# Will this change to a Trainium2 kernel pass its check?

The kernel runs 3 model parts in a row (retnet, hunyuan, clip) on the 8 cores of one Trainium2 chip. It is written with Tile and Bass and kept as a source tree under src/, which a build step joins into one file. The check builds it, runs it in the instruction-level simulator with the race detector on, and compares the outputs with a reference. The source before the change passes.

## The change

~~~diff
--- a/src/common/matmul.py
+++ b/src/common/matmul.py
@@ -1,9 +1,10 @@
 from src.common.names import ALU
-def product(nc, out, pairs, opens=True, closes=True, **how):
+def product(nc, out, pairs, opens=True, closes=True, beside=(), **how):
     pairs = list(pairs)
     for i, (lhsT, rhs) in enumerate(pairs):
         first, last = opens and i == 0, closes and i == len(pairs) - 1
         done = nc.tensor.matmul(out, lhsT, rhs, start=first, stop=last, **how)
+        next(iter(beside), None)
     return done
 def accumulate(nc, slots):
     for out, lhsT, rhs, opens, last in slots:
--- a/src/hunyuan/layer.py
+++ b/src/hunyuan/layer.py
@@ -13,14 +13,14 @@
     prepare_up, residual_rows, split_gate, up_first, up_second,
 )
 from src.hunyuan.loads import load_attention, load_cross, load_down, load_ffn
-from src.hunyuan.mod import finish_mod, share_mod2, share_mod345
+from src.hunyuan.mod import finish_mod, part_mod2, share_mod2, share_mod345
 from src.hunyuan.oproj import o_group, residual_base, turn_mix
 from src.hunyuan.plan import ORDER_ATTENTION, ORDER_CROSS, ORDER_HEADS, ORDER_OUTPUT
 from src.hunyuan.qkv import alloc_qkv_phase, ln_apply, ln_stats, qk_turn, qkv_matmul, qkv_norm, turn_tiles
 from src.hunyuan.vectors import setup_constants, turn_head_vectors, turn_vectors
 STEPS = {
     "t": turn_tiles, "s": ln_stats, "a": ln_apply, "q": qkv_matmul, "n": qkv_norm, "k": qk_turn, "h": turn_head_vectors,
-    "mod": lambda L, i=345: share_mod2(L) if i == 2 else share_mod345(L), "e": first_max,
+    "part": lambda L, _: part_mod2(L), "mod": lambda L, i=345: share_mod2(L) if i == 2 else share_mod345(L), "e": first_max,
     "E": exp_scores, "V": weigh_values, "M": score_max, "R": max_row, "X": share_mix,
     "w": lambda L, n: L.warm_pe(n), "memT": text_turn,
     "kv": text_kv, "kn": text_norm, "vec": turn_vectors, "f": finish_mod, "base": residual_base, "mix": turn_mix,
--- a/src/hunyuan/mod.py
+++ b/src/hunyuan/mod.py
@@ -20,14 +20,22 @@
     split(nc, L.sil, t[:])
 def natural_log(L):
     L.nc.scalar.preload_act_table_set("natural_log_exp_and_others")
-@scoped
-def mod_matvec(L, pieces, cols, part):
+def mod_matmuls(L, pieces, cols, part, at_once=None):
     nc, n = L.nc, len(cols)
     ps = L.bank("mod", [128, len(pieces) * n, 2])
     for k, rows in ((0, 128), (1, 48)):
-        accumulate(nc, [(ps[:, i * n + j, :], w[k][:, c], L.sil[0:rows, k, :], i + j + k == 0, k == 1)
-                        for i, w in enumerate(pieces) for j, c in enumerate(cols)])
+        slots = [(ps[:, i * n + j, :], w[k][:, c], L.sil[0:rows, k, :], i + j + k == 0, k == 1)
+                 for i, w in enumerate(pieces) for j, c in enumerate(cols)]
+        step = at_once if at_once and k == 0 else len(slots)
+        for at in range(0, len(slots), step):
+            accumulate(nc, slots[at:at + step])
+            if step < len(slots):
+                yield
     nc.vector.tensor_reduce(part, ps[:], AX.X, ALU.add)
+@scoped
+def mod_matvec(L, pieces, cols, part):
+    for _ in mod_matmuls(L, pieces, cols, part):
+        pass
 def mod_finish(L, every, dst, bias):
     nc = L.nc
     nc.vector.tensor_reduce(dst, every.rearrange("p r t -> p t r"), AX.X, ALU.add)
@@ -36,16 +44,20 @@
     L.m01 = L.tile("m01", [128, 8, 2 * KT])
     L.part01 = L.tile("part01", [128, 2 * KT])
     L.mod01 = L.tile("mod01", [128, 2 * KT])
-def share_mod01(L, block):
-    mod_matvec(L, L.wm01, [slice(t, D, KT) for t in range(KT)], L.part01[:])
+def matmuls_mod01(L):
+    return mod_matmuls(L, L.wm01, [slice(t, D, KT) for t in range(KT)], L.part01[:], at_once=2)
+def share_mod01(L, block, matmuls):
+    for _ in matmuls:
+        pass
     block.broadcast(L.m01[:], L.part01[:], "m01", repeat="R p t -> S p R t")
 def finish_mod01(L):
     mod_finish(L, L.m01[:], L.mod01[:], L.b01[:].rearrange("p i t -> p (i t)"))
     L.nc.vector.tensor_scalar(L.mod01[:, KT:], L.mod01[:, KT:], 1.0, None, ALU.add)
+def part_mod2(L):
+    L.part2 = L.tile("part2", [128, KT])
+    mod_matvec(L, L.wm2, COLS[0:KT], L.part2[:])
 def share_mod2(L):
-    part = L.tile("part2", [128, KT])
-    mod_matvec(L, L.wm2, COLS[0:KT], part[:])
-    L.block.broadcast(L.m2[:], part[:], "m2", repeat="R p t -> S p R t")
+    L.block.broadcast(L.m2[:], L.part2[:], "m2", repeat="R p t -> S p R t")
 def share_mod345(L):
     part = L.tile("part345", [128, 3 * KT])
     mod_matvec(L, L.wm345, COLS, part[:])
--- a/src/hunyuan/plan.py
+++ b/src/hunyuan/plan.py
@@ -1,5 +1,5 @@
 ORDER_HEADS = """
-t01 D s2 a2 q0 Y4 s3 a3 n0 q1 Y5 stores t23 h n1 q2 k0 s4 a4 n2 q3 k1 s5 a5 n3 t45 own mod2 q4 k2 n4 q5 k3 n5
+t01 D s2 a2 q0 Y4 s3 a3 n0 q1 Y5 stores t23 h n1 q2 k0 s4 a4 n2 q3 k1 s5 a5 n3 part2 t45 own mod2 q4 k2 n4 q5 k3 n5
 e10 k4 k5
 """
 ORDER_ATTENTION = """
--- a/src/retnet/config.py
+++ b/src/retnet/config.py
@@ -42,6 +42,7 @@
     def __init__(self, program, ins, out):
         super().__init__(program, "retnet", ins, out, AREA_OF, ROTATING, ("w_o", "w_up", "w_down"))
         self.bank = Banks(self.arena, "retnet")
+        self.beside = ()
         for name in TILES.split():
             setattr(self, name, {})
 
--- a/src/retnet/ffn.py
+++ b/src/retnet/ffn.py
@@ -18,7 +18,7 @@
     for g in range(D // DV):
         cols = slice(g * DV, (g + 1) * DV)
         ps = L.bank("d_ps", [P, DV])
-        product(L.nc, ps[:], [(L.hidT[b][:, j, :], L.wdn.row(j)[:, cols]) for j in range(NE)])
+        product(L.nc, ps[:], [(L.hidT[b][:, j, :], L.wdn.row(j)[:, cols]) for j in range(NE)], beside=L.beside)
         L.nc.scalar.copy(L.part[b][:, cols], ps[:])
     to_owners = dict(rearrange="R p (S n) -> S p R n", sizes={"n": CW})
     L.ffn_block.broadcast(L.recv[b][:], L.part[b][:], f"part{b}", read=SENT, **to_owners)
--- a/src/retnet/plan.py
+++ b/src/retnet/plan.py
@@ -13,6 +13,6 @@
 qk5 gate4 M4 rope5 O0 v5 V5 X0 O1 s5 fade5 g5 G5 X1
 """
 ORDER_LAST_MIX = "pv5 ln5 o2 gate5 r2 T5"
-FFN_FIRST, FFN_SECOND, FFN_THIRD = "O3 X2 U0 X3", "O4 t0 U1 X4 O5", "X5 D0 t1 U2 D1 t2 Y0 U3 D2 t3 Y1"
+FFN_FIRST, FFN_SECOND, FFN_THIRD = "O3 X2 U0 X3", "O4 t0 U1 X4 O5", "t1 U2 D1 t2 Y0 U3 D2 t3 Y1"
 FFN_LAST = ("U4", "D3 t4 Y2"), ("U5", "D4 t5 Y3")
 
--- a/src/schedule.py
+++ b/src/schedule.py
@@ -9,7 +9,7 @@
 from src.clip.start import first_norm_rows
 from src.clip.vectors import spread_first_vectors
 from src.hunyuan.config import Layer as Hunyuan, RUN
-from src.hunyuan.mod import finish_mod01, mod01_tiles, natural_log, share_mod01, silu_cond
+from src.hunyuan.mod import finish_mod01, matmuls_mod01, mod01_tiles, natural_log, share_mod01, silu_cond
 from src.hunyuan.qkv import alloc_heads, ln_apply, ln_stats
 from src.retnet.ffn import parts_sent, rows_sent, store_rows
 from src.retnet.plan import FFN_FIRST, FFN_LAST, FFN_SECOND, FFN_THIRD
@@ -37,8 +37,11 @@
     silu_cond(h)
     retnet.feed_forward(r, FFN_SECOND)
     retnet.open_rows(r)
-    share_mod01(h, r.ffn_block)
     alloc_heads(h)
+    r.beside = matmuls_mod01(h)
+    retnet.feed_forward(r, "X5 D0")
+    share_mod01(h, r.ffn_block, r.beside)
+    r.beside = ()
     retnet.feed_forward(r, FFN_THIRD)
     hunyuan.prepare(h)
     h.x = [rows(r.rows[b][:]) for b in sorted(r.rows)]
~~~

## Review

The diff drops the scoped decorator from the generator mod_matmuls, takes its bank named mod lazily inside the down product, and moves alloc_heads and part2 earlier. Where are scoped, the banks, the arenas and the tiles part01, part2, m01, d_ps and mod defined or placed in src?

~~~text
$ grep -rnE 'def scoped|class Banks|class Arena|part01|part2|part345|m01|"mod"|\bmod\b|d_ps|alloc_heads|open_rows' src
src/retnet/layer.py:56:def open_rows(L):
src/retnet/ffn.py:20:        ps = L.bank("d_ps", [P, DV])
src/hunyuan/config.py:26:    "cond": "early", "b01": "early", "bqkv": "early", "sil": "early", "part01": "early",
src/hunyuan/config.py:27:    "hrows": "early", "m01": "m01", "mod01": "m01", "own": "own", "memx": "memx", "memT": "memT", "wckv": "w_ckv",
src/hunyuan/layer.py:16:from src.hunyuan.mod import finish_mod, share_mod2, share_mod345
src/hunyuan/layer.py:23:    "mod": lambda L, i=345: share_mod2(L) if i == 2 else share_mod345(L), "e": first_max,
src/hunyuan/plan.py:9:ORDER_OUTPUT = "kv0 kn0 kv1 kn1 mod gain share vec f21 base mix0 w3 mix1 gate o0 o1 o2"
src/hunyuan/mod.py:26:    ps = L.bank("mod", [128, len(pieces) * n, 2])
src/hunyuan/mod.py:36:    L.m01 = L.tile("m01", [128, 8, 2 * KT])
src/hunyuan/mod.py:37:    L.part01 = L.tile("part01", [128, 2 * KT])
src/hunyuan/mod.py:40:    mod_matvec(L, L.wm01, [slice(t, D, KT) for t in range(KT)], L.part01[:])
src/hunyuan/mod.py:41:    block.broadcast(L.m01[:], L.part01[:], "m01", repeat="R p t -> S p R t")
src/hunyuan/mod.py:43:    mod_finish(L, L.m01[:], L.mod01[:], L.b01[:].rearrange("p i t -> p (i t)"))
src/hunyuan/mod.py:46:    part = L.tile("part2", [128, KT])
src/hunyuan/mod.py:50:    part = L.tile("part345", [128, 3 * KT])
src/hunyuan/loads.py:32:    L.wm01, plan = plan_wmod(L, "mod01_", 0, 22 * 128, L.areas["w_mod01"], pieces=2)
src/hunyuan/loads.py:71:    L.wm345, mod = plan_wmod(L, "mod345_", 33 * 128, 33 * 128, L.areas["w_mod345"])
src/hunyuan/loads.py:73:    L.stream.later(chunks[:3] + L.wcq.loads("w_cq") + mod + chunks[3:])
src/hunyuan/qkv.py:80:def alloc_heads(L):
src/schedule.py:12:from src.hunyuan.mod import finish_mod01, mod01_tiles, natural_log, share_mod01, silu_cond
src/schedule.py:13:from src.hunyuan.qkv import alloc_heads, ln_apply, ln_stats
src/schedule.py:34:    retnet.open_ffn(r, [h.m01], ["m01"])
src/schedule.py:39:    retnet.open_rows(r)
src/schedule.py:41:    alloc_heads(h)
src/common/arena.py:9:class Arena:
src/common/arena.py:21:class Banks:
src/common/order.py:20:def scoped(fn):
src/common/memory.py:29:place("hunyuan", "hunyuan.text", memT=4096, w_ckv=5632, early=1920, m01=1024)
src/common/memory.py:54:        h.w_mod01 h.w_qkv h.early h.m01""",
src/common/memory.py:57:        h.m01 h.xn h.w_qkv h.heads h.hT h.early""",
src/common/memory.py:59:        fixed h.hT h.own h.heads h.memx h.m01 h.xn h.x h.w_qkv h.early h.w_mod2 h.w_ckv h.kept_a h.kept_b""",
src/common/memory.py:61:        fixed h.w_o_a h.own h.heads h.memx h.m01 h.w_o_b h.pt h.mix h.w_co_b h.memT h.w_ckv h.kept_a h.kept_b""",
src/common/memory.py:87:        "o_ps": "175767", "x1_ps": "532323", "u_ps": "454545", "hidT_ps": "111113", "d_ps": 5 * "0267" + "6734",
src/common/memory.py:91:        "cond": "5", "mod": "673", "heads": "7", "tp": "012", "qk": "34", "vv": "56", "tq": "7", "first_max": "012345012015",
~~~

The grep placed d_ps and mod bank digits in src/common/memory.py lines 87 and 91, the Banks class in src/common/arena.py line 21, and scoped in src/common/order.py line 20. How are the regions laid out phase by phase?

~~~text
$ cat -n src/common/memory.py | sed -n '1,80p'
1	END = 212832
2	AREAS = {"fixed": (0, 512)}
3	def place(layer, on, **sizes):
4	    at = AREAS[on][0] if isinstance(on, str) else on
5	    for name, size in sizes.items():
6	        AREAS[name if "." in name else f"{layer}.{name}"] = at, size
7	        at += size
8	place("retnet", 512, keep=20960)
9	place("retnet", 21504, w_o=16384, w_up=16384, landing=49152, small=2112, sends=5728, xts=24672, proj=56320, cycle=8192, attn=12288)
10	place("retnet", "retnet.landing", own_rows=1344, ga8=704, xown=22528, xr=16384, cs=3072, gap=3072, zero=1024, squares=1024)
11	place("retnet", "retnet.landing", part=24576, rows=24576)
12	place("retnet", "retnet.xts", xT=12288, xall=12384)
13	place("retnet", "retnet.xts", w_down=12288)
14	place("retnet", "retnet.proj", **{"hunyuan.w_mod01": 11264}, x1=4096)
15	place("retnet", 160512, recv=24576, tail=24704)
16	place("retnet", "retnet.sends", y=3072)
17	place("hunyuan", "retnet.keep", w_o_a=16896, own=4096)
18	place("hunyuan", "retnet.w_o", heads=11264, memx=4096, gap=512, hT=16896)
19	place("hunyuan", "retnet.w_o", gathered=16896, part=5632)
20	place("hunyuan", "hunyuan.part", w_o_b=14080, spare=1792)
21	place("hunyuan", "hunyuan.w_mod01", xn=11264)
22	place("hunyuan", "retnet.rows", x=24576)
23	place("hunyuan", "retnet.xall", w_qkv=11616)
24	place("hunyuan", "retnet.small", work=24640, middle=16896, text=13824, kept_a=32800, kept_b=21248)
25	place("hunyuan", "hunyuan.work", lead=8288, pt=13824, mix=2112)
26	place("hunyuan", "retnet.w_down", w_mod2=8288)
27	place("hunyuan", "hunyuan.work", cross=24640)
28	place("hunyuan", "hunyuan.work", t4=7168, xb=10688, u3=4608)
29	place("hunyuan", "hunyuan.text", memT=4096, w_ckv=5632, early=1920, m01=1024)
30	place("hunyuan", "hunyuan.text", second=13824)
31	place("hunyuan", "retnet.landing", w_cq=30976, w_co_a=16896)
32	place("hunyuan", "hunyuan.middle", w_co_b=14080)
33	place("hunyuan", "hunyuan.w_o_a", w_up=16896)
34	place("hunyuan", "hunyuan.middle", w_mod345=16896)
35	place("hunyuan", "hunyuan.w_cq", w_down=16896, gate=5632, hid=9216, recv=16896)
36	place("hunyuan", "hunyuan.gate", part_b=5632)
37	place("hunyuan", 8192, part_c=5632)
38	place("clip", "hunyuan.own", tokens_a=2816, **{"hunyuan.o_a": 1280})
39	place("clip", "hunyuan.w_up", xn=7680)
40	place("clip", "hunyuan.w_up", late=15744, **{"hunyuan.o_b": 1152})
41	place("clip", "hunyuan.gathered", h0=6400, hid=6400, x=3200)
42	place("clip", "hunyuan.part", hm=6400, mix=2048, own=5120)
43	place("clip", "hunyuan.spare", cols=1792)
44	place("clip", "hunyuan.w_down", w_up=25600, w_down=25600, smask=10240, pt=4096, y=7680, other=7680, probs=8960)
45	place("clip", "hunyuan.text", recv=9600, temp=4224)
46	place("clip", "hunyuan.kept_a", w_qkv=20480, masks=2560, rows=960, tokens_bc=7680, yall=15360, ha=6400)
47	place("clip", "clip.tokens_bc", w_o=7680)
48	STAGES = {
49	    "retnet start": """
50	        fixed r.keep r.w_o r.w_up r.own_rows r.ga8 r.xown r.xr r.cs r.gap r.zero r.squares r.xT r.xall r.proj r.cycle r.attn""",
51	    "retnet attention": "fixed r.keep r.w_o r.w_up r.landing r.small r.sends r.w_down r.xall r.proj r.cycle r.attn",
52	    "retnet ffn": """
53	        fixed r.keep r.w_o r.w_up r.landing r.small r.sends r.w_down r.x1 r.recv r.tail
54	        h.w_mod01 h.w_qkv h.early h.m01""",
55	    "retnet rows": """
56	        fixed r.keep r.part r.rows r.small r.y r.w_down r.x1 r.recv r.tail
57	        h.m01 h.xn h.w_qkv h.heads h.hT h.early""",
58	    "hunyuan heads": """
59	        fixed h.hT h.own h.heads h.memx h.m01 h.xn h.x h.w_qkv h.early h.w_mod2 h.w_ckv h.kept_a h.kept_b""",
60	    "hunyuan attention": """
61	        fixed h.w_o_a h.own h.heads h.memx h.m01 h.w_o_b h.pt h.mix h.w_co_b h.memT h.w_ckv h.kept_a h.kept_b""",
62	    "hunyuan cross": "fixed h.w_o_a h.w_o_b h.w_cq h.w_co_a h.w_co_b h.cross h.second h.kept_a h.kept_b h.gathered",
63	    "hunyuan up": """
64	        fixed h.w_up h.gathered h.part h.w_down h.gate h.hid h.recv h.t4 h.xb h.u3 h.second h.kept_b
65	        c.tokens_a c.w_qkv c.masks c.rows c.tokens_bc c.cols c.other""",
66	    "hunyuan down": """
67	        fixed h.part_c h.o_a h.o_b h.part h.w_down h.part_b h.hid h.recv h.t4 h.second h.kept_b
68	        c.tokens_a c.w_qkv c.masks c.rows c.tokens_bc c.cols c.other""",
69	    "clip start": """
70	        fixed h.o_a h.o_b c.xn c.tokens_a c.h0 c.hid c.x c.hm c.mix c.own c.cols c.other c.w_qkv c.masks c.rows
71	        c.tokens_bc c.yall c.ha""",
72	    "clip": """
73	        fixed h.o_a h.o_b c.late c.h0 c.hid c.x c.hm c.mix c.own c.cols c.w_up c.w_down c.other c.smask c.pt c.probs
74	        c.y c.recv c.temp c.w_qkv c.masks c.rows c.w_o c.yall c.ha""",
75	}
76	def check(stage, names):
77	    full = {"r": "retnet", "h": "hunyuan", "c": "clip"}
78	    spans = [(*AREAS[".".join(full.get(part, part) for part in name.split("."))], name) for name in names.split()]
79	    spans.sort()
80	    for (at, size, name), (start, _, other) in zip(spans, [*spans[1:], (END, 0, "the end")]):
~~~

The grep also showed the Arena class at line 9 and Banks at line 21 of src/common/arena.py. How does a bank named mod get its PSUM slot?

~~~text
$ cat -n src/common/arena.py | sed -n '1,70p'
1	from src.common.memory import AREAS, BANKS, END
2	from src.common.names import F32
3	BANK = 2048
4	def size_of(shape, dtype):
5	    size = 4 if dtype == F32 else 2
6	    for n in shape[1:]:
7	        size *= n
8	    return -(-size // 32) * 32
9	class Arena:
10	    def __init__(self, tc, stack):
11	        self.sbuf = stack.enter_context(tc.sbuf_pool(name="arena", bufs=1))
12	        self.psum = stack.enter_context(tc.psum_pool(name="banks", bufs=1))
13	        self.serial = 0
14	    def at(self, name, shape, dtype, offset):
15	        assert offset + size_of(shape, dtype) <= END, name
16	        self.serial += 1
17	        return self.sbuf.tile(shape, dtype, name=f"{name}_{self.serial}", offset=offset)
18	    def bank(self, name, shape, dtype, b):
19	        self.serial += 1
20	        return self.psum.tile(shape, dtype, name=f"{name}_{self.serial}", offset=BANK * b)
21	class Banks:
22	    def __init__(self, arena, layer):
23	        self.arena, self.plan = arena, BANKS[layer]
24	        self.taken = dict.fromkeys(self.plan, 0)
25	    def __call__(self, name, shape, dtype=F32):
26	        k, self.taken[name] = self.taken[name], self.taken[name] + 1
27	        return self.arena.bank(name, shape, dtype, int(self.plan[name][k % len(self.plan[name])]))
28	class GivenBanks(Banks):
29	    given = ()
30	    def __call__(self, name, shape, dtype=F32):
31	        b, *self.given = self.given
32	        assert str(b) in self.plan[name], name
33	        return self.arena.bank(name, shape, dtype, b)
34	class Ring:
35	    def __init__(self, arena, name, first, size, n, shape, dtype):
36	        self.arena, self.name, self.first, self.size, self.n = arena, name, first, size, n
37	        self.shape, self.dtype, self.turn = shape, dtype, 0
38	    def next(self, shape=None, dtype=None):
39	        shape, dtype = shape or self.shape, dtype or self.dtype
40	        assert size_of(shape, dtype) <= self.size, self.name
41	        k, self.turn = self.turn, (self.turn + 1) % self.n
42	        return self.arena.at(self.name, shape, dtype, self.first + k * self.size)
43	class Area:
44	    def __init__(self, arena, name):
45	        self.arena, self.name = arena, name
46	        self.start, self.size = AREAS[name]
47	        self.used, self.rings = 0, {}
48	    def take(self, name, size, at=None):
49	        if at is None:
50	            at, self.used = self.used, self.used + size
51	        assert at + size <= self.size, (self.name, name, at, size, self.size)
52	        return self.start + at
53	    def tile(self, name, shape, dtype, at=None):
54	        return self.arena.at(name, shape, dtype, self.take(name, size_of(shape, dtype), at))
55	    def ring(self, name, shape, dtype, n, at=None, room=None):
56	        size = room or size_of(shape, dtype)
57	        return Ring(self.arena, name, self.take(name, n * size, at), size, n, shape, dtype)
58	    def turn(self, name, shape, dtype, n=2, room=None):
59	        if name not in self.rings:
60	            self.rings[name] = self.ring(name, shape, dtype, n, room=room)
61	        return self.rings[name].next(shape, dtype)
~~~

Lines 9-27 of src/common/arena.py show that each bank call takes the next digit and places a fresh PSUM tile at 2048 times it; the mod plan begins with 6 and d_ps begins 0267, so the third d_ps tile of D0 meets the mod bank. Hazards: this bank clash, the SBUF slot of part2, and the m01 send order. How many products does one d_ps group hold?

~~~text
$ cat -n src/retnet/ffn.py | sed -n '1,60p'
1	from src.common.handover import rows_to_all, store
2	from src.common.matmul import add_up, product
3	from src.common.names import ACT, ALU, BF, CORES, P
4	from src.retnet.attn import turn_rows
5	from src.retnet.config import CW, D, DV, KD, NB, NE, NJ, SENT
6	def up_proj(L, b):
7	    L.u_ps[b] = L.bank("u_ps", [P, DV])
8	    x1 = lambda c, j: L.x1r[b][:, c, j * P:(j + 1) * P].bitcast(BF)
9	    pairs = [(x1(*divmod(k, NJ)), L.wup.row(k)) for k in range(KD)]
10	    product(L.nc, L.u_ps[b][:], pairs)
11	def gelu(L, b):
12	    L.hid[b] = L.scratch("hid", [P, DV], BF)
13	    L.nc.scalar.activation(L.hid[b][:], L.u_ps[b][:], ACT.Gelu_apprx_tanh, scale=L.rs2[b][:])
14	def turn_hid(L, b):
15	    L.hidT[b] = turn_rows(L, L.hid[b], "hidT")
16	def down_proj(L, b):
17	    L.part[b] = L.scratch("part", [P, D], BF)
18	    for g in range(D // DV):
19	        cols = slice(g * DV, (g + 1) * DV)
20	        ps = L.bank("d_ps", [P, DV])
21	        product(L.nc, ps[:], [(L.hidT[b][:, j, :], L.wdn.row(j)[:, cols]) for j in range(NE)])
22	        L.nc.scalar.copy(L.part[b][:, cols], ps[:])
23	    to_owners = dict(rearrange="R p (S n) -> S p R n", sizes={"n": CW})
24	    L.ffn_block.broadcast(L.recv[b][:], L.part[b][:], f"part{b}", read=SENT, **to_owners)
25	def parts_sent(L):
26	    L.ffn_block.wait_reads(SENT, NB, L.part.values())
27	def add_parts(L, b):
28	    nc, r = L.nc, L.recv[b]
29	    if b < NB - 2:
30	        t = L.scratch("total", [P, CORES // 2, CW])
31	        nc.vector.tensor_tensor(out=t[:], in0=r[:, 0:4, :], in1=r[:, 4:8, :], op=ALU.add)
32	        nc.vector.tensor_tensor(out=t[:, 0:2, :], in0=t[:, 0:2, :], in1=t[:, 2:4, :], op=ALU.add)
33	        nc.vector.tensor_tensor(out=t[:, 0, :], in0=t[:, 0, :], in1=t[:, 1, :], op=ALU.add)
34	        total = t[:, 0, :]
35	    else:
36	        ps = L.bank("sum_ps", [P, CW])
37	        add_up(nc, ps[:], L.ident, [r[:, i, :] for i in range(CORES)])
38	        total = ps[:]
39	    nc.vector.tensor_tensor(out=L.ys[:, b, :], in0=total, in1=L.x1[b][:], op=ALU.add)
40	def hand_rows(L, b):
41	    rows_to_all(L.rows_block, L.rows[b], L.ys[:, b, :], f"row{b}", read=SENT)
42	def rows_sent(L):
43	    L.rows_block.wait_reads(SENT, NB, [L.ys])
44	def store_rows(L, b):
45	    out = L.out[b * P:(b + 1) * P, :].rearrange("t (c d) -> t c d", c=CORES)
46	    store(L.program, L.nc.sync, out, L.rows[b][:])
~~~

The bank reading left open how many steps each generator run takes and how long bank 6 stays with the mod tile. Which values do NE, DV, D and KT hold, and where are COLS, feed_forward and ROTATING defined in src?

~~~text
$ grep -rnE '\bNE\b.*=|\bDV\b.*=|^D\b.*=|^D,|\bKT\b.*= |^P\b.*=|ROTATING|def feed_forward|def open_ffn|def tile\(|COLS =|beside|def broadcast|scoped|"early"|mod2|tile_critical|ffn_block' src
src/retnet/config.py:4:T, D, H, DV = 768, 2048, 8, 512
src/retnet/config.py:9:NE = DV // P
src/retnet/config.py:34:ROTATING = {
src/retnet/config.py:43:        super().__init__(program, "retnet", ins, out, AREA_OF, ROTATING, ("w_o", "w_up", "w_down"))
src/retnet/layer.py:48:def open_ffn(L, landing, slots):
src/retnet/layer.py:54:    L.ffn_block = L.exchange.open(landing, slots, stream="ffn")
src/retnet/layer.py:61:def feed_forward(L, order):
src/retnet/ffn.py:24:    L.ffn_block.broadcast(L.recv[b][:], L.part[b][:], f"part{b}", read=SENT, **to_owners)
src/retnet/ffn.py:26:    L.ffn_block.wait_reads(SENT, NB, L.part.values())
src/retnet/loads.py:50:    bulk, early = ([start_load(L, n, lane) for n in names.split()] for lane, names in (("bulk", LOADS), ("early", LOADS_EARLY)))
src/retnet/out.py:25:    block = L.mix_block if b in EARLY else L.ffn_block
src/hunyuan/cross.py:4:from src.common.order import scoped
src/hunyuan/cross.py:8:@scoped
src/hunyuan/cross.py:17:@scoped
src/hunyuan/cross.py:27:@scoped
src/hunyuan/cross.py:30:@scoped
src/hunyuan/cross.py:50:@scoped
src/hunyuan/cross.py:67:@scoped
src/hunyuan/cross.py:75:@scoped
src/hunyuan/cross.py:92:@scoped
src/hunyuan/cross.py:99:@scoped
src/hunyuan/cross.py:107:@scoped
src/hunyuan/cross.py:114:@scoped
src/hunyuan/config.py:6:KT = D // 128
src/hunyuan/config.py:26:    "cond": "early", "b01": "early", "bqkv": "early", "sil": "early", "part01": "early",
src/hunyuan/config.py:27:    "hrows": "early", "m01": "m01", "mod01": "m01", "own": "own", "memx": "memx", "memT": "memT", "wckv": "w_ckv",
src/hunyuan/config.py:35:ROTATING = {
src/hunyuan/config.py:41:PLACED = "w_o_a w_o_b w_mod01 w_mod2 w_mod345 w_qkv w_cq w_co_a w_co_b w_up w_down o_a o_b"
src/hunyuan/config.py:44:        super().__init__(program, "hunyuan", ins, out, AREA_OF, ROTATING, PLACED.split())
src/hunyuan/layer.py:16:from src.hunyuan.mod import finish_mod, share_mod2, share_mod345
src/hunyuan/layer.py:23:    "mod": lambda L, i=345: share_mod2(L) if i == 2 else share_mod345(L), "e": first_max,
src/hunyuan/attn.py:3:from src.common.order import scoped
src/hunyuan/attn.py:17:@scoped
src/hunyuan/plan.py:2:t01 D s2 a2 q0 Y4 s3 a3 n0 q1 Y5 stores t23 h n1 q2 k0 s4 a4 n2 q3 k1 s5 a5 n3 t45 own mod2 q4 k2 n4 q5 k3 n5
src/hunyuan/vectors.py:2:from src.common.order import scoped
src/hunyuan/vectors.py:12:@scoped
src/hunyuan/vectors.py:22:@scoped
src/hunyuan/mod.py:3:from src.common.order import scoped
src/hunyuan/mod.py:5:COLS = [slice(128 * j, 128 * j + 128) for j in range(3 * KT)]
src/hunyuan/mod.py:6:@scoped
(87 lines in all)
~~~

NE is 512 // 128 = 4, and D // DV is 2048 // 512 = 4, if P is 128 as its use suggests. That gives 16 generator steps in D0, while the mod matmuls need 12, so the third d_ps group meets a live mod tile. Is the mod digit string with first digit 6 in the hunyuan plan?

~~~text
$ cat -n src/common/memory.py | sed -n '76,100p'
76	def check(stage, names):
77	    full = {"r": "retnet", "h": "hunyuan", "c": "clip"}
78	    spans = [(*AREAS[".".join(full.get(part, part) for part in name.split("."))], name) for name in names.split()]
79	    spans.sort()
80	    for (at, size, name), (start, _, other) in zip(spans, [*spans[1:], (END, 0, "the end")]):
81	        assert at % 32 == 0 and at + size <= start, (stage, name, other)
82	for item in STAGES.items():
83	    check(*item)
84	BANKS = {
85	    "retnet": {
86	        "v_ps": "076000", "g_ps": "543226", "qk_ps": "212613", "st_ps": "27175724", "mix_ps": "045341", "mixT_ps": "534660",
87	        "o_ps": "175767", "x1_ps": "532323", "u_ps": "454545", "hidT_ps": "111113", "d_ps": 5 * "0267" + "6734",
88	        "sum_ps": "7",
89	    },
90	    "hunyuan": {
91	        "cond": "5", "mod": "673", "heads": "7", "tp": "012", "qk": "34", "vv": "56", "tq": "7", "first_max": "012345012015",
92	        "s": "01", "st": "24", "row": "7", "pv": "6", "warm": "6724", "memT": "01", "kv": "45", "kT": "6", "vectors": "6",
93	        "own": "12", "mixT": "3", "acc": "012", "cq": "01", "css": "2", "cs": "34730147", "ctp": "5", "cpv": "6", "m2T": "2",
94	        "co": "017", "mean": "3", "gate": "56", "var": "4", "bup": "7", "up": "012345", "x2": "67", "dn": "012345", "sum": "0",
95	    },
96	    "clip": {"t": "12", "mm": "345", "s": "67"},
97	}
~~~

The bank object at src/common/arena.py line 20 calls psum.tile with an explicit offset, and the grep left the release rule open. Which lines of the library decide how a tile placed at an offset over an older live tile waits for or releases it?

~~~text
$ grep -rnE 'offset.*overlap|overlap|releas|def tile\(|deadlock|use.after' lib/concourse/tile.py
(library or docs, not printed)
~~~

The earlier grep put scoped at line 20 of src/common/order.py, and the changed matmuls_mod01 goes without it. What does scoped do to the tiles made inside a function?

~~~text
$ cat -n src/common/order.py | sed -n '1,60p'
1	from concourse import mybir
2	def after(tc, later, earlier, reason):
3	    info = mybir.DependencyInfo(mybir.DependencyClass.Sync, mybir.DependencyReason.DATA)
4	    tc.add_manual_dep(later.ins, earlier.ins.name, info, reason=reason)
5	def beside(tc, later, earlier, reason):
6	    tc.declare_no_dep(later.ins, earlier.ins, reason=reason)
7	def seen_by(engine, tiles):
8	    return engine.keepalive_nop([engine.lower_ap(t[:]) for t in tiles])
9	def open_gate(gate, tile, engine):
10	    engine.keepalive_nop([engine.lower_ap(tile)]).then_inc(gate, 1)
11	def run_words(layer, order, steps):
12	    for word in order.split():
13	        name = word.rstrip("0123456789")
14	        steps[name](layer, *map(int, word[len(name):]))
15	def chain(*steps):
16	    def all_of_them(layer, *at):
17	        for step in steps:
18	            step(layer, *at)
19	    return all_of_them
20	def scoped(fn):
21	    def run(layer, *args, **kw):
22	        tag = fn.__name__ + "_".join(str(a) for a in args if isinstance(a, (int, str)))
23	        with layer.nc.named_scope(tag):
24	            return fn(layer, *args, **kw)
25	    return run
~~~

The scoped decorator only opens a named scope, so its loss frees or holds no memory; mod takes 6 first, and D0 takes 0, 2, 6, 7. The library grep named lib/concourse/tile.py line 2724 and the pool alloc and release text at 2735. Does a new tile wait for the old one's last traced use?

~~~text
$ cat -n lib/concourse/tile.py | sed -n '2705,2775p'
(library or docs, not printed)
~~~

The release rule for a tile placed by offset still has to be found, because it decides what the third d_ps tile over the live mod tile in bank 6 means. Which pages of docs describe the slot wait, the release and the order of instructions on an engine?

~~~text
$ grep -rnE 'offset=|same offset|overlapping tile|slot.*(wait|free|releas)|releas.*(slot|tile)|program order|deadlock|cycle|last use|stale|dead tile' docs
(library or docs, not printed)
~~~

The result named line 167 of docs/SKILL.md as a pointer on tiles placed by offset and on a scheduler-chosen order. Which lines of the library state what a tile placed at an offset does when an earlier tile on the same bytes is still used later in the trace?

~~~text
$ grep -rnE 'same bytes|placed tile|at an offset|``offset``|offset=N|still (live|used|in use)|used after|after its release|older tile|earlier tile|manual_schedule|slot (is|was) (freed|released)|waits for (the )?release' lib/concourse
(library or docs, not printed)
~~~

Those lines gave no rule; they pointed to lib/concourse/tile_rust.pyi, line 667, for manual_schedule. The rule still decides bank 6. Which lines of that stub tell how a tile with an offset meets an earlier tile, when a slot is released, and whether the scheduler keeps traced order?

~~~text
$ grep -rnE 'offset.*(tile|pool)|tile.*offset|overlap|releas|deadlock|program order|trace order|traced order|reorder|priority' lib/concourse/tile_rust.pyi
(library or docs, not printed)
~~~

The stub says a priority picks among ready instructions; it gave no rule for an offset tile over one still used later. Bank 6 is therefore likely decided by a release wait, and part2 and the m01 send order stay open. Does the check report a cycle of waits, and on which tiles?

## Verdict

1. The diff turns the mod01 matmuls into a generator advanced once after each matmul of D0, so the mod tile and the d_ps tiles are now live together. Before, share_mod01 ran whole, ahead of FFN_THIRD.
2. The step count: retnet/config.py gives DV = 512, D = 2048 and NE = DV // P; with P = 128, likely, that is 4 groups of 4 matmuls. The mod01 slots are 2 pieces by KT = 11 columns, 22; by twos they take 11 steps, and step 12 issues the second half and the tensor_reduce. Steps 9 to 12 fall in the third group.
3. The banks: memory.py line 91 starts mod at 6; line 87 gives D0 the digits 0, 2, 6, 7. Banks.__call__ places each tile at 2048 times its digit, with no other guard. The third d_ps tile is thus made on bank 6 while mod matmuls and the reduction are still to be traced.
4. The weightiest risk: the third d_ps tile likely waits for the release of the mod tile, whose last users are traced after it, and the later mod matmuls likely wait behind that tile in turn. This likely comes out as a cycle.
5. Losing scoped only loses a named scope (order.py lines 20-25).
6. Open: the place of part2, and the m01 broadcast now after that of part0 on ffn_block; both weigh less.

Forecast: deadlock.

## The check

~~~text
tile_stack_retnet_hunyuan_clip_b.py: 50 modules, 3030 lines
E   concourse.bass_interp.DeadlockException: Deadlock detected!
E   Tile d_ps_272_1851 (needed by I-1852, InstMatmult from src/common/matmul.py:6) is waiting for a slot of tag 'offset=12288 bytes=2048 bufs=1 align_bytes=32' of pool 'banks' (bufs=1); all of that tag's slots are held by mod_270_1824.
E   If the tiles on a line above must be live at the same time, raise bufs= for their tag or give some of them another tag.
E   If tiles on the same bytes must be live at the same time, give one of them other bytes, for example with offset= or a larger ring window.
Core 0 deadlocked waiting for tile slot d_ps_272_1851 (space=PSUM, bytes=262144, tag=Some("offset=12288 bytes=2048 bufs=1 align_bytes=32_banks_98")) in I-1852
(cores stuck: [0]; every core's waits and its program are in check.log)
1 failed
~~~

## Finding the cause

The check answered the question of the cycle: d_ps_272_1851 waits for offset 12288, bank 6 of 2048 bytes, held by mod_270_1824. The earlier grep put open_ffn, open_rows and feed_forward at lines 48 to 61 of src/retnet/layer.py. Which steps do the words X, D, t and U call there?

~~~text
$ cat -n src/retnet/layer.py | sed -n '1,75p'
1	from src.common.exchange import numbered
2	from src.common.names import BF, CORES, P, U16
3	from src.common.order import chain, run_words
4	from src.common.weights import Tiled, standing
5	from src.retnet.attn import fade_scores, norm_gate, norm_stats, scores, share_mix, turn_mix, values
6	from src.retnet.config import CW, EARLY, H, Layer, NB, NE, NJ, SENT
7	from src.retnet.ffn import add_parts, down_proj, gelu, hand_rows, turn_hid, up_proj
8	from src.retnet.loads import load_weights, start_tiles
9	from src.retnet.out import out_proj, residual, second_rms, send_x1
10	from src.retnet.plan import ORDER_ATTN, ORDER_FFN, ORDER_LAST_MIX
11	from src.retnet.proj import evac_g, evac_v, g_proj, qk_quarter, rope, v_proj
12	from src.retnet.startup import startup
13	from src.retnet.tables import later_factors, row_stats, setup_fade, setup_gap
14	STEPS = {
15	    "f": later_factors, "W": load_weights,
16	    **{f"q{q}": qk_quarter(n) for n, q in enumerate("abcd")}, "qk": chain(*map(qk_quarter, range(4))), "v": v_proj,
17	    "g": g_proj, "rope": rope, "V": evac_v, "G": evac_g, "s": scores, "fade": fade_scores, "pv": values,
18	    "ln": norm_stats, "gate": norm_gate, "M": chain(turn_mix, share_mix), "T": turn_mix, "m": share_mix,
19	    "o": out_proj, "r": residual, "O": chain(out_proj, residual), "X": send_x1,
20	    "U": chain(second_rms, up_proj, gelu), "t": turn_hid, "D": down_proj, "Y": chain(add_parts, hand_rows),
21	}
22	def start(program, ins, out):
23	    L = Layer(program, ins, out)
24	    L.wo = Tiled(ins["w_o"], standing("wo", L.areas["w_o"]), inner=NE)
25	    L.wup = Tiled(ins["w_up"], standing("wup", L.areas["w_up"]), inner=NJ)
26	    setup_gap(L)
27	    start_tiles(L)
28	    startup(L)
29	    L.stream.hold(L.nc.gpsimd, "v7")
30	    block = L.exchange.open_first([L.xall], "xT")
31	    L.stream.hold(L.nc.gpsimd, "q1")
32	    L.sent_xt = block.broadcast(L.xall[:], L.xown[:], "xT")
33	    row_stats(L)
34	    setup_fade(L)
35	    return L
36	def x1_landing(L, name, blocks):
37	    for b in blocks:
38	        L.x1r[b] = L.tile(name, [P, CORES, NJ * P + 2], U16)
39	    return [L.x1r[b] for b in blocks]
40	def attention(L):
41	    for b in range(NB):
42	        L.mr[b] = L.tile("mr", [P, H, NE, P], BF)
43	    landing = [*L.mr.values(), *x1_landing(L, "x1r", EARLY)]
44	    L.mix_block = L.exchange.open(landing, numbered(mix=NB, x1_=len(EARLY)), stream="mix")
45	    run_words(L, ORDER_ATTN, STEPS)
46	def last_mix(L):
47	    run_words(L, ORDER_LAST_MIX, STEPS)
48	def open_ffn(L, landing, slots):
49	    later = range(len(EARLY), NB)
50	    for b in range(NB):
51	        L.recv[b] = L.tile("recv", [P, CORES, CW], BF)
52	    landing = [*x1_landing(L, "x1r_late", later), *L.recv.values(), *landing]
53	    slots = [f"x1_{b}" for b in later] + numbered(part=NB) + [SENT] + slots
54	    L.ffn_block = L.exchange.open(landing, slots, stream="ffn")
55	    share_mix(L, NB - 1)
56	def open_rows(L):
57	    L.ys = L.tile("ys", [P, NB, CW], BF)
58	    for b in range(NB):
59	        L.rows[b] = L.tile("rows", [P, CORES, CW], BF)
60	    L.rows_block = L.exchange.open([*L.rows.values()], numbered(row=NB) + [SENT], stream="rows")
61	def feed_forward(L, order):
62	    run_words(L, order, STEPS)
~~~

A first digit for mod outside 0, 2, 6 and 7 would keep clear of all d_ps tiles of D0. The retnet plan has x1_ps, u_ps, hidT_ps, o_ps and sum_ps beside d_ps. Which lines of src take each of these banks?

~~~text
$ grep -rnE 'bank\(|GivenBanks|mod_matvec|mod_matmuls|_ps\[' src
src/retnet/proj.py:12:            L.qk_ps[b] = L.bank("qk_ps", [P, 4, P])
src/retnet/proj.py:14:        product(L.nc, L.qk_ps[b][:, group, :], [(w.row(k)[:, group % 2::2], xt(L, b, k)) for k in range(KD)])
src/retnet/proj.py:18:        ps = getattr(L, banks)[b] = L.bank(banks, [P, DV], F32)
src/retnet/proj.py:24:    ps = L.qk_ps[b][:].rearrange("p (a s) t -> p s a t", s=2)
src/retnet/proj.py:35:    L.nc.scalar.activation(L.V[b][:], L.v_ps[b][:], ACT.Copy, scale=L.rv[:, b:b + 1])
src/retnet/proj.py:38:    L.nc.scalar.activation(L.sg[b][:], L.g_ps[b][:], ACT.Silu, scale=L.rs[:, b:b + 1])
src/retnet/startup.py:12:        self.v, self.g = ([L.bank(n, [P, DV]) for _ in FIRST] for n in ("v_ps", "g_ps"))
src/retnet/startup.py:13:        self.qk = [L.bank("qk_ps", [P, 4, P]) for _ in range(2)]
src/retnet/attn.py:6:    L.st_ps[b] = [L.bank("st_ps", [P, 4, P]) for _ in range(0, b + 1, 4)]
src/retnet/attn.py:8:        out = L.st_ps[b][d // 4][:, d % 4, :]
src/retnet/attn.py:12:    for i, ps in enumerate(L.st_ps[b]):
src/retnet/attn.py:19:    L.mix_ps[b] = L.bank("mix_ps", [P, DV])
src/retnet/attn.py:20:    product(L.nc, L.mix_ps[b][:], [(L.pT[b][:, d, :], L.V[b - d][:]) for d in range(b + 1)])
src/retnet/attn.py:25:    row_moments(nc, L.mix_ps[b][:], stats[:], mv[:])
src/retnet/attn.py:36:    nc.scalar.activation(mix[:], L.mix_ps[b][:], ACT.Identity, scale=rstd[:], bias=shift[:])
src/retnet/attn.py:39:    ps = L.bank(name + "_ps", [P, NE, P], BF)
src/retnet/ffn.py:7:    L.u_ps[b] = L.bank("u_ps", [P, DV])
src/retnet/ffn.py:10:    product(L.nc, L.u_ps[b][:], pairs)
src/retnet/ffn.py:13:    L.nc.scalar.activation(L.hid[b][:], L.u_ps[b][:], ACT.Gelu_apprx_tanh, scale=L.rs2[b][:])
src/retnet/ffn.py:20:        ps = L.bank("d_ps", [P, DV])
src/retnet/ffn.py:36:        ps = L.bank("sum_ps", [P, CW])
src/retnet/out.py:6:    L.o_ps[b] = L.bank("o_ps", [P, CW])
src/retnet/out.py:7:    product(L.nc, L.o_ps[b][:], [(L.mr[b][:, h, j, :], L.wo.row(h * NE + j)) for h in range(H) for j in range(NE)])
src/retnet/out.py:11:    nc.vector.tensor_tensor(out=L.x1b[b][:], in0=L.o_ps[b][:], in1=L.xs[:, b, :], op=ALU.add)
src/retnet/out.py:13:    nc.vector.tensor_tensor(out=L.x1[b][:], in0=L.o_ps[b][:], in1=L.xs[:, b, :], op=ALU.add)
src/retnet/out.py:19:    ps = L.bank("x1_ps", [P, NJ, P], BF)
src/hunyuan/cross.py:13:        tp = L.bank("memT", [128, 4, 256], BF)
src/hunyuan/cross.py:20:    kv = L.bank("kv", [128, 2, SL])
src/hunyuan/cross.py:33:    tq = L.bank("kT", [128, 2, 2, 128], BF)
src/hunyuan/cross.py:53:    acc = L.bank("cq", [128, 4, OWN])
src/hunyuan/cross.py:71:    ss = L.bank("css", [OWN, 4])
src/hunyuan/cross.py:81:        s = L.bank("cs", [OWN, 2, M_TXT])
src/hunyuan/cross.py:95:    tp = L.bank("ctp", [128, 8, OWN], BF)
src/hunyuan/cross.py:102:    pv = L.bank("cpv", [OWN, 4, E + 1])
src/hunyuan/cross.py:111:    tp = L.bank("m2T", [128, 8, OWN], BF)
src/hunyuan/cross.py:118:        L.co = [L.bank("co", [128, 4, OWN]) for _ in range(3)]
src/hunyuan/config.py:47:        warm(self.nc, self.bank("warm", [128, 512])[:], self.wide[:, 0:128], self.wide[:], n)
src/hunyuan/attn.py:14:    s = L.bank(bank, [128, 512])[:, 0:keys.stop - keys.start]
src/hunyuan/attn.py:24:    row = L.bank("row", [128, 384])
src/hunyuan/attn.py:35:    st = L.bank("st", [128, 2, 512])
(90 lines in all)
~~~

The message names mod_270_1824 as the holder and I-1852 as the waiting InstMatmult; the log may list what else waits. Which lines of check.log speak of what another instruction waits for?

~~~text
$ grep -rnE 'mod_270|d_ps_27|waiting for|held by' check.log
3:Core 0, ins I-1853, InstMatmult from src/common/matmul.py:11 deadlocked waiting for instruction I-1852, InstMatmult from src/common/matmul.py:6 to start in instruction I-1853
4:Core 0, ins I-1854, InstMatmult from src/common/matmul.py:11 deadlocked waiting for instruction I-1853, InstMatmult from src/common/matmul.py:11 to start in instruction I-1854
5:Core 0, ins I-1855, InstMatmult from src/common/matmul.py:6 deadlocked waiting for instruction I-1852, InstMatmult from src/common/matmul.py:6 to start in instruction I-1855
6:Core 0, ins I-1855, InstMatmult from src/common/matmul.py:6 deadlocked waiting for instruction I-1854, InstMatmult from src/common/matmul.py:11 to start in instruction I-1855
7:Core 0, ins I-1856, InstMatmult from src/common/matmul.py:11 deadlocked waiting for instruction I-1854, InstMatmult from src/common/matmul.py:11 to start in instruction I-1856
8:Core 0, ins I-1856, InstMatmult from src/common/matmul.py:11 deadlocked waiting for instruction I-1853, InstMatmult from src/common/matmul.py:11 to start in instruction I-1856
9:Core 0, ins I-1856, InstMatmult from src/common/matmul.py:11 deadlocked waiting for instruction I-1855, InstMatmult from src/common/matmul.py:6 to start in instruction I-1856
10:Core 0, ins I-1857, InstMatmult from src/common/matmul.py:11 deadlocked waiting for instruction I-1854, InstMatmult from src/common/matmul.py:11 to start in instruction I-1857
11:Core 0, ins I-1857, InstMatmult from src/common/matmul.py:11 deadlocked waiting for instruction I-1856, InstMatmult from src/common/matmul.py:11 to start in instruction I-1857
12:Core 0, ins I-1857, InstMatmult from src/common/matmul.py:11 deadlocked waiting for instruction I-1853, InstMatmult from src/common/matmul.py:11 to start in instruction I-1857
13:Core 0, ins I-1858, InstMatmult from src/common/matmul.py:6 deadlocked waiting for instruction I-1857, InstMatmult from src/common/matmul.py:11 to start in instruction I-1858
14:Core 0, ins I-1858, InstMatmult from src/common/matmul.py:6 deadlocked waiting for instruction I-1855, InstMatmult from src/common/matmul.py:6 to start in instruction I-1858
15:Core 0, ins I-1859, InstMatmult from src/common/matmul.py:11 deadlocked waiting for instruction I-1857, InstMatmult from src/common/matmul.py:11 to start in instruction I-1859
16:Core 0, ins I-1859, InstMatmult from src/common/matmul.py:11 deadlocked waiting for instruction I-1854, InstMatmult from src/common/matmul.py:11 to start in instruction I-1859
17:Core 0, ins I-1859, InstMatmult from src/common/matmul.py:11 deadlocked waiting for instruction I-1856, InstMatmult from src/common/matmul.py:11 to start in instruction I-1859
18:Core 0, ins I-1859, InstMatmult from src/common/matmul.py:11 deadlocked waiting for instruction I-1853, InstMatmult from src/common/matmul.py:11 to start in instruction I-1859
[cut]
~~~

The log shows I-1853 waiting for I-1852 to start and the listed matmuls after it waiting for earlier ones, so these matmuls keep traced order. The x1_ps tiles are taken at src/retnet/out.py line 19, u_ps at src/retnet/ffn.py line 7. Does the word X hold a bank past its own step, and what reads it?

~~~text
$ cat -n src/retnet/out.py | sed -n '1,50p'
1	from src.common.matmul import product, turn
2	from src.common.names import ACT, ALU, AX, BF, F32, P, U16
3	from src.common.norm import mean_square, rsqrt_pow
4	from src.retnet.config import CW, D, EARLY, EPS_RMS, H, NE, NJ
5	def out_proj(L, b):
6	    L.o_ps[b] = L.bank("o_ps", [P, CW])
7	    product(L.nc, L.o_ps[b][:], [(L.mr[b][:, h, j, :], L.wo.row(h * NE + j)) for h in range(H) for j in range(NE)])
8	def residual(L, b):
9	    nc = L.nc
10	    L.x1b[b] = L.scratch("x1b", [P, CW], BF)
11	    nc.vector.tensor_tensor(out=L.x1b[b][:], in0=L.o_ps[b][:], in1=L.xs[:, b, :], op=ALU.add)
12	    L.x1[b] = L.tile("x1" if b in EARLY else "x1_late", [P, CW])
13	    nc.vector.tensor_tensor(out=L.x1[b][:], in0=L.o_ps[b][:], in1=L.xs[:, b, :], op=ALU.add)
14	    L.x1s[b] = L.scratch("x1s", [P, NJ * P + 2], U16)
15	    junk = L.scratch("x1junk", [P, CW], BF)
16	    nc.scalar.activation(junk[:], L.x1[b][:], ACT.Square, accum_out=L.x1s[b][:, NJ * P:].bitcast(F32))
17	def send_x1(L, b):
18	    nc = L.nc
19	    ps = L.bank("x1_ps", [P, NJ, P], BF)
20	    turn(nc, ps, [L.x1b[b][:, j::NJ] for j in range(NJ)], L.ident)
21	    nc.vector.tensor_tensor(
22	        out=L.x1s[b][:, 0:NJ * P].bitcast(BF).rearrange("p (j t) -> p j t", t=P), in0=ps[:],
23	        in1=L.gmT.unsqueeze(2).to_broadcast([P, NJ, P]), op=ALU.mult,
24	    )
25	    block = L.mix_block if b in EARLY else L.ffn_block
26	    block.broadcast(L.x1r[b][:], L.x1s[b][:], f"x1_{b}")
27	def second_rms(L, b):
28	    nc = L.nc
29	    ss, mse, L.rs2[b] = (L.scratch(n, [P, 1]) for n in ("ss2", "mse2", "rs2"))
30	    sums = L.x1r[b][:, :, NJ * P:].bitcast(F32).rearrange("p c o -> p (c o)")
31	    nc.vector.reduce_sum(out=ss[:], in_=sums, axis=AX.X)
32	    mean_square(nc, mse[:], ss[:], D, EPS_RMS)
33	    rsqrt_pow(nc, L.rs2[b][:], mse[:], L.neghalf[:])
~~~

A second point stayed open, the SBUF place of part2, whose name no earlier source line of src/hunyuan/config.py showed. Which area does Layer.tile give a tile named part2?

~~~text
$ cat -n src/hunyuan/config.py | sed -n '1,50p'
1	from src.common.arena import Banks
2	from src.common.matmul import warm
3	from src.common.names import EVERY
4	from src.common.program import Stages
5	T, D, H, E = 768, 1408, 16, 88
6	KT = D // 128
7	NT = T // 128
8	M_TXT, D_TXT = 256, 1024
9	HID = 6144 // 8
10	HT = HID // 128
11	SL = D // 8
12	OWN = T // 8
13	HALF = OWN // 2
14	RUN = 16
15	SCALE = 0.106600358
16	EPS = 1e-6
17	def input_shard_spec():
18	    cols, rows, vec = (None, EVERY), (EVERY, None), (EVERY,)
19	    return {
20	        "cond": cols, "w_mod": rows,
21	        "w_q": cols, "w_k": cols, "w_v": cols, "b_q": vec, "b_k": vec, "b_v": vec,
22	        "w_ck": cols, "w_cv": cols, "b_ck": vec, "b_cv": vec,
23	        "w_up": cols, "b_up": vec, "w_down": rows,
24	    }
25	AREA_OF = {
26	    "cond": "early", "b01": "early", "bqkv": "early", "sil": "early", "part01": "early",
27	    "hrows": "early", "m01": "m01", "mod01": "m01", "own": "own", "memx": "memx", "memT": "memT", "wckv": "w_ckv",
28	    "Kall": "kept_a", "Vall": "kept_a", "mixg": "kept_a", "kc": "kept_a", "vc": "kept_a", "x1T": "kept_a",
29	    "x1b": "kept_a", "mixT": "kept_a", "qT": "heads", "kT": "heads", "V": "heads", "hT": "hT",
30	    "qc": "second", "cT": "second", "x2rows": "second", "rall": "second", "x2tok": "second", "cAll": "gathered",
31	    "mix2": "cross", "x2b": "cross", "csq": "cross", "gate": "gate", "hid": "hid", "xb": "xb", "recv": "recv",
32	    "part_a": "part", "part_b": "part_b", "part_c": "part_c",
33	    "": "kept_b",
34	}
35	ROTATING = {
36	    "xh": ("xn", 4), "pt": ("pt", 3), "mix": ("mix", 2), "u": ("kept_a", 2), "p": ("cross", 2), "cpt": ("cross", 2),
37	    "q2": ("cross", 2), "u3": ("u3", 3), "t4": ("t4", 2),
38	    **{name: ("kept_b", 2) for name in ("sq", "rec", "cneg", "crec")}, "lnst": ("kept_b", 3), "z": ("kept_b", 3),
39	    **{name: ("kept_b", 4) for name in ("ss", "zn", "neg", "negb")},
40	}
41	PLACED = "w_o_a w_o_b w_mod01 w_mod2 w_mod345 w_qkv w_cq w_co_a w_co_b w_up w_down o_a o_b"
42	class Layer(Stages):
43	    def __init__(self, program, ins, out):
44	        super().__init__(program, "hunyuan", ins, out, AREA_OF, ROTATING, PLACED.split())
45	        self.bank = Banks(self.arena, "hunyuan")
46	    def warm_pe(self, n):
47	        warm(self.nc, self.bank("warm", [128, 512])[:], self.wide[:, 0:128], self.wide[:], n)
~~~

The third point left open was the order around the moved m01 broadcast. The diff edits the sequence in src/schedule.py. Which steps stand before and after the generator run?

~~~text
$ cat -n src/schedule.py | sed -n '22,75p'
22	        hunyuan_loads.prefetch(h)
23	        retnet.last_mix(r)
24	        retnet_to_hunyuan(r, h)
25	        hunyuan.attention(h)
26	        hunyuan.output(h)
27	        hunyuan.cross(h)
28	        hunyuan.second_norm(h)
29	        c = Clip(program, ins["clip"], outs[2])
30	        hunyuan_to_clip(h, c)
31	        program.exchange.close()
32	def retnet_to_hunyuan(r, h):
33	    mod01_tiles(h)
34	    retnet.open_ffn(r, [h.m01], ["m01"])
35	    retnet.feed_forward(r, FFN_FIRST)
36	    hunyuan_loads.prefetch_qkv(h, [r.x1r[b] for b in (1, 2, 3)])
37	    silu_cond(h)
38	    retnet.feed_forward(r, FFN_SECOND)
39	    retnet.open_rows(r)
40	    alloc_heads(h)
41	    r.beside = matmuls_mod01(h)
42	    retnet.feed_forward(r, "X5 D0")
43	    share_mod01(h, r.ffn_block, r.beside)
44	    r.beside = ()
45	    retnet.feed_forward(r, FFN_THIRD)
46	    hunyuan.prepare(h)
47	    h.x = [rows(r.rows[b][:]) for b in sorted(r.rows)]
48	    finish_mod01(h)
49	    h.neghalf = r.neghalf
50	    for tt, (up, down) in enumerate(FFN_LAST):
51	        retnet.feed_forward(r, up)
52	        ln_stats(h, tt)
53	        ln_apply(h, tt)
54	        retnet.feed_forward(r, down)
55	    natural_log(h)
56	    for b in (0, 1, 2):
57	        store_rows(r, b)
58	    def last_product(_):
59	        retnet.feed_forward(r, "D5")
60	    def last_rows(_, b):
61	        retnet.feed_forward(r, f"Y{b}")
62	    def last_stores(_):
63	        hunyuan_loads.load_mod2(h, r.recv[5])
64	        for b in (3, 4, 5):
65	            store_rows(r, b)
66	        hunyuan_loads.load_rest(h)
67	    def own(_):
68	        parts_sent(r)
69	        hunyuan.open_first(h)
70	        own_rows(h.block, h.own[:], r.ys[:], "own", RUN)
71	        rows_sent(r)
72	    hunyuan.heads(h, {"D": last_product, "Y": last_rows, "stores": last_stores, "own": own})
73	def hunyuan_to_clip(h, c):
74	    clip_loads.prefetch(c)
75	    tokens = clip.token_tiles(c, hunyuan.D)
~~~

src/schedule.py showed the generator starting under X5 D0, and part2 goes to kept_b by the empty name. The word own calls parts_sent and rows_sent, and part2 is now before it. Which retnet tiles, such as part, ys and x1s, lie in areas that kept_b may share?

~~~text
$ cat -n src/retnet/config.py | sed -n '10,52p'
10	EPS_RMS = 1e-6
11	EPS_LN = 1e-5
12	def input_shard_spec() -> dict[str, tuple]:
13	    return {
14	        "w_q": (None, EVERY),
15	        "w_k": (None, EVERY),
16	        "w_v": (None, EVERY),
17	        "w_g": (None, EVERY),
18	        "w_o": (None, EVERY),
19	        "w_up": (None, EVERY),
20	        "w_down": (EVERY, None),
21	        "g_m": (EVERY,),
22	        "log_decay": (EVERY,),
23	    }
24	FIRST = (0, 1, 2)
25	LATER = NB - len(FIRST)
26	LATER_W = LATER * (NJ * P + 2)
27	EARLY = (0, 1)
28	SENT = "sent"
29	AREA_OF = {
30	    "own_rows": "own_rows", "ga8": "ga8", "xown": "xown", "xr": "xr", "cos_rows": "cs", "sin_rows": "cs", "gap": "gap",
31	    "zero": "zero", "squares": "squares", "mr": "landing", "rows": "rows", "xT": "xT", "xall": "xall", "cosT": "proj",
32	    "sinT": "proj", "qk": "attn", "V": "attn", "recv": "recv", "x1r_late": "tail", "x1_late": "x1", "ys": "y", "": "keep",
33	}
34	ROTATING = {
35	    **{f"rope{i}": ("proj", 1) for i in range(4)}, "pT": ("cycle", 2), "mixg": ("cycle", 2), "sg": ("cycle", 3),
36	    **{name: ("small", 2) for name in ("bn", "mv", "ve", "negm", "rstd", "shift", "x1b", "ss2", "mse2", "rs2")},
37	    "x1junk": ("small", 1), "mixT": ("sends", 4), "x1s": ("sends", 3), "hid": ("tail", 2), "hidT": ("tail", 2),
38	    "part": ("part", NB), "total": ("tail", 1),
39	}
40	TILES = "qk_ps v_ps g_ps qk V sg st_ps pT mix_ps ln mixg mixT mr o_ps x1 x1b x1s x1r rs2 u_ps hid hidT part recv rows"
41	class Layer(Stages):
42	    def __init__(self, program, ins, out):
43	        super().__init__(program, "retnet", ins, out, AREA_OF, ROTATING, ("w_o", "w_up", "w_down"))
44	        self.bank = Banks(self.arena, "retnet")
45	        self.beside = ()
46	        for name in TILES.split():
47	            setattr(self, name, {})
~~~

The result answered: part lies in the area part and ys in y, and tail, which kept_b likely shares, holds x1r_late, hid, hidT and total, none of them named in own. The cause stays bank 6. Does the build accept the mod01 tile on bank 4, and does the run match the reference?

The message names d_ps_272_1851, needed by I-1852, waiting for offset 12288, which is bank 6 of 2048 bytes, held by mod_270_1824. In src/common/memory.py, line 91 gives mod the first digit 6, and line 87 gives D0 the digits 0, 2, 6, 7. The change set r.beside in src/schedule.py line 41, so product advances the mod01 generator once per D0 matmul. It needs 12 advances: 11 pairs of 22 slots, then the second half with the tensor_reduce. Groups one and two hold 8 advances, so at the third d_ps tile the mod tile still has four advances to go. The printed log lines show I-1853 to I-1859 waiting for earlier matmuls to start. Those that must free bank 6 stand behind I-1852, and I-1852 waits for bank 6.

~~~diff
--- a/src/common/memory.py
+++ b/src/common/memory.py
@@ -88,7 +88,7 @@
         "sum_ps": "7",
     },
     "hunyuan": {
-        "cond": "5", "mod": "673", "heads": "7", "tp": "012", "qk": "34", "vv": "56", "tq": "7", "first_max": "012345012015",
+        "cond": "5", "mod": "473", "heads": "7", "tp": "012", "qk": "34", "vv": "56", "tq": "7", "first_max": "012345012015",
         "s": "01", "st": "24", "row": "7", "pv": "6", "warm": "6724", "memT": "01", "kv": "45", "kT": "6", "vectors": "6",
         "own": "12", "mixT": "3", "acc": "012", "cq": "01", "css": "2", "cs": "34730147", "ctp": "5", "cpv": "6", "m2T": "2",
         "co": "017", "mean": "3", "gate": "56", "var": "4", "bup": "7", "up": "012345", "x2": "67", "dn": "012345", "sum": "0",
~~~

The slot wait in D0 should go, since D0 takes 0, 2, 6 and 7 and the mod01 tile takes 4. The u_ps tile of U0 on bank 4 is read by gelu before, and U2 takes bank 4 after the reduction is traced. The check likely passes; the moved part2 and m01 broadcast are the remaining risks.

~~~text
tile_stack_retnet_hunyuan_clip_b.py: 50 modules, 3030 lines
Relative error of output 0 in the simulator: 4.580e-03
Relative error of output 1 in the simulator: 5.367e-03
Relative error of output 2 in the simulator: 6.754e-03
1 passed
~~~

## Why

The build failed in Tile's scheduler over PSUM bank 6. In src/common/memory.py mod began with digit 6, and d_ps takes 0, 2, 6 and 7 in D0. The change advances the mod01 generator inside product, so the third d_ps tile was traced after 8 of its 12 advances, with mod matmuls and the tensor_reduce still to come. The message shows d_ps_272_1851, needed by I-1852, waiting for the slot held by mod_270_1824; the log shows I-1853, a matmul from line 11 of src/common/matmul.py, waiting for I-1852 to start. The one later edit, "673" to "473", put the mod01 tile on bank 4, and the check passed.

Here the build held where the mod01 work was traced whole before d_ps took its bank, or where D0 used other banks, and failed where a d_ps tile took that bank midway.

Read before the verdict: src/common/memory.py:1-80, src/common/arena.py:1-70, src/retnet/ffn.py:1-60, src/common/memory.py:76-100, src/common/order.py:1-60, lib/concourse/tile.py:2705-2775.
